# Will this change to a Trainium2 kernel pass its check?

The kernel runs 3 model parts in a row (wan, longf, mobilellm) on the 8 cores of one Trainium2 chip. It is written with Tile and Bass and kept as a source tree under src/, which a build step joins into one file. The check builds it, runs it in the instruction-level simulator with the race detector on, and compares the outputs with a reference. The source before the change passes.

## The change

~~~diff
--- a/src/common/stream.py
+++ b/src/common/stream.py
@@ -2,16 +2,24 @@
 from src.common.types import BF16
 SLOT = 4608
 SLOTS, MORE = 10, 3
+PIECE = 1536
 def ring_bufs(stages, more_from):
     return [Buf("ring", (128, SLOT), BF16, stages[0], stages[-1], copies=SLOTS), Buf("ring_more", (128, SLOT), BF16, more_from, stages[-1], copies=MORE)]
 class Load:
     def __init__(self, name, *parts):
-        self.name, self.parts = name, parts
+        self.name, self.parts = name, [piece for part in parts for piece in _pieces(*part)]
     def issue(self, tc, slot, sem):
         with tc.tile_critical(done={(sem, 16 * len(self.parts)): [slot]}):
-            for where, cols, src in self.parts:
+            for where, cols, rows, src in self.parts:
                 dst = view(slot, *where)
-                tc.nc.sync.dma_start(out=dst if cols is None else dst[:, :, cols], in_=src).then_inc(sem, 16)
+                if rows is not None:
+                    dst = dst[:, rows, :] if cols is None else dst[:, rows, cols]
+                tc.nc.sync.dma_start(out=dst, in_=src).then_inc(sem, 16)
+def _pieces(where, cols, src):
+    if len(where[2]) == 1:
+        return [(where, cols, None, src)]
+    k, step = where[2][0], max(1, PIECE // src.shape[2])
+    return [(where, cols, slice(a, min(k, a + step)), src[:, a:min(k, a + step), :]) for a in range(0, k, step)]
 class Stream:
     def __init__(self, tc, arena, loads, grow_at):
         self.tc, self.arena, self.loads = tc, arena, list(loads)
~~~

## Review

Nothing has been read yet. The change splits weight loads into pieces of at most 1536 columns and scales the semaphore target to 16 per piece. This look asks how the stream file issues loads, which semaphores it uses and what waits on the slots.

~~~text
$ cat -n src/common/stream.py | sed -n '1,80p'
1	from src.common.arena import Buf
2	from src.common.types import BF16
3	SLOT = 4608
4	SLOTS, MORE = 10, 3
5	def ring_bufs(stages, more_from):
6	    return [Buf("ring", (128, SLOT), BF16, stages[0], stages[-1], copies=SLOTS), Buf("ring_more", (128, SLOT), BF16, more_from, stages[-1], copies=MORE)]
7	class Load:
8	    def __init__(self, name, *parts):
9	        self.name, self.parts = name, parts
10	    def issue(self, tc, slot, sem):
11	        with tc.tile_critical(done={(sem, 16 * len(self.parts)): [slot]}):
12	            for where, cols, src in self.parts:
13	                dst = view(slot, *where)
14	                tc.nc.sync.dma_start(out=dst if cols is None else dst[:, :, cols], in_=src).then_inc(sem, 16)
15	class Stream:
16	    def __init__(self, tc, arena, loads, grow_at):
17	        self.tc, self.arena, self.loads = tc, arena, list(loads)
18	        self.issued, self.slots = 0, {}
19	        self.sems = [tc.alloc_semaphore(f"ring{i}") for i in range(SLOTS + MORE)]
20	        self.order, turn = [], 0
21	        names = [load.name for load in self.loads]
22	        for n in range(len(names)):
23	            at = n - names.index(grow_at)
24	            joined = at >= 0 and at % (SLOTS + MORE) < MORE
25	            self.order.append(SLOTS + at % (SLOTS + MORE) if joined else turn % SLOTS)
26	            turn += not joined
27	    def ahead(self, n=1):
28	        for _ in range(min(n, len(self.loads) - self.issued)):
29	            load, place = self.loads[self.issued], self.order[self.issued]
30	            slot = self.arena.next("ring" if place < SLOTS else "ring_more")
31	            load.issue(self.tc, slot, self.sems[place])
32	            self.issued += 1
33	            self.slots[load.name] = slot
34	    def hold(self, net, t):
35	        here = net.local("held")
36	        with self.tc.tile_critical(done={(here, 1): []}):
37	            self.tc.nc.sync.wait_ge(t.line.recv, t.arrive)
38	            self.tc.nc.sync.nop().then_inc(here, 1)
39	    def get(self, name, off=0, parts=128, shape=None):
40	        while name not in self.slots:
41	            self.ahead()
42	        return view(self.slots[name], off, parts, shape)
43	def view(slot, off, parts, shape):
44	    n = 1
45	    for d in shape:
46	        n *= d
47	    assert off + n <= SLOT, (off, shape)
48	    flat = slot[0:parts, off:off + n]
49	    return flat if len(shape) == 1 else flat.rearrange("p (a b) -> p a b", a=shape[0])
50	def tall(src, cols):
51	    return src.rearrange("(k p) n -> p k n", p=128)[:, :, cols]
~~~

Load.issue puts all DMAs on the sync queue inside one tile_critical whose done target is 16 per part, and hold() puts a wait on the same sync engine. This look asks where Load, Stream, ahead, hold and get are used over src.

~~~text
$ grep -rnE 'Load\(|Stream\(|\.ahead\(|\.hold\(|tall\(|ring_bufs|\.parts\b|\.issue\(|stream\.get' src
src/wan/proj.py:9:        w = ctx.stream.get(f"{weight}.{i // 3}", shape=(12, 384))
src/wan/proj.py:62:        w = ctx.stream.get(f"{weight}.{c}", shape=(12, 384))
src/wan/reduce.py:12:            w, at = ctx.stream.get(f"{weight}.{m // 6}", shape=(6, 768)), 128 * (m % 6)
src/wan/cross.py:17:            w = ctx.stream.get(f"w_cq.{i // 3}", shape=(12, 384))
src/wan/layer.py:10:    ctx.stream.ahead(3)
src/wan/layer.py:12:    ctx.stream.ahead(4)
src/wan/layer.py:15:    ctx.stream.ahead(3)
src/wan/layer.py:88:    ctx.stream.hold(net, ctx.arrivals[-1])
src/wan/source.py:11:    wk, wv = ctx.stream.get("w_ckv", shape=(12, COLS)), ctx.stream.get("w_ckv", 12 * COLS, shape=(12, COLS))
src/wan/plan.py:58:    out = [Load("w_mod_a", ((0, 128, (12, 384)), None, tall(ins["wan_w_mod"], bass.ds(rank * 384, 384))))]
src/wan/plan.py:60:        out.append(Load(f"{w}.{c}", ((0, 128, (12, n)), None, tall(ins["wan_" + w], slice(384 * c, 384 * c + n)))))
src/wan/plan.py:66:        out.append(Load(f"w_mod_b.{c}", ((0, 128, (12, 384)), None, tall(ins["wan_w_mod"], at))))
src/wan/plan.py:67:    out.append(Load("w_ckv", ((0, 128, (12, 192)), None, tall(ins["wan_w_ck"], slice(0, 192))),
src/wan/plan.py:68:                    ((12 * 192, 128, (12, 192)), None, tall(ins["wan_w_cv"], slice(0, 192)))))
src/wan/plan.py:74:                out.append(Load(f"{w}.{c}", ((0, 128, (6, 768)), None, tall(ins["wan_" + w], slice(768 * c, 768 * c + 768)))))
src/wan/plan.py:80:        out.append(Load(f"w_down.{c}", ((0, 128, (17, 256)), None, tall(down[0:17 * 128, :], cols)),
src/wan/mod.py:21:        w = ctx.stream.get(slot, shape=(12, 384))
src/wan/ffn.py:41:        w = ctx.stream.get(f"w_up.{c}", shape=(12, n))
src/wan/ffn.py:57:        w, last = ctx.stream.get(slot, shape=(17, 256)), ctx.stream.get(slot, 17 * 256, 64, (256,))
src/mobilellm/plan.py:34:        Load("m_q", ((0, 128, (9, 512)), None, tall(w["q"], slice(0, 512)))),
src/mobilellm/plan.py:35:        Load("m_qkv", (b, slice(0, 64), tall(w["q"], slice(512, 576))), (b, slice(64, 256), tall(w["k"], slice(0, 192))),
src/mobilellm/plan.py:36:             (b, slice(256, 448), tall(w["v"], slice(0, 192)))),
src/mobilellm/plan.py:37:        Load("m_o", ((0, 128, (4, D)), None, tall(w["o"][0:512, :], slice(0, D)))),
src/mobilellm/plan.py:38:        Load("m_o_last", ((0, 64, (D,)), None, w["o"][512:576, :])),
src/mobilellm/plan.py:42:            out.append(Load(f"m_{n}.{c}", ((0, 128, (9, 512)), None, tall(w[n], slice(512 * c, 512 * c + 512)))))
src/mobilellm/plan.py:44:        out.append(Load(f"m_down.{c}", ((0, 128, (12, 384)), None, tall(w["down"], slice(384 * c, 384 * c + 384)))))
src/mobilellm/sublayer.py:13:    w, last = ctx.stream.get("m_o", shape=(4, D)), ctx.stream.get("m_o_last", 0, 64, (D,))
src/mobilellm/sublayer.py:60:            w = ctx.stream.get(f"m_{n}.{c}", shape=(9, 512))
src/mobilellm/sublayer.py:73:        w = ctx.stream.get(f"m_down.{c}", shape=(12, WIDTH))
src/mobilellm/qkv.py:27:    wb = ctx.stream.get("m_qkv", shape=(9, 448))
src/mobilellm/qkv.py:31:    wa = ctx.stream.get("m_q", shape=(9, 512))
src/schedule.py:7:from src.common.stream import Stream, ring_bufs
src/schedule.py:26:    arena = Arena(sbuf, [*ring_bufs(stages, "w_cross"), *consts.bufs(stages), *wan_plan.bufs(), *longf_plan.bufs(stages[0]), *mobilellm_plan.bufs(stages[0])], stages)
src/schedule.py:32:        ctx.stream = Stream(tc, arena, wan_plan.loads(ins, ctx.rank) + longf_plan.loads(ins) + mobilellm_plan.loads(ins), "w_up.4")
src/schedule.py:44:            ctx.stream.ahead(99)
src/common/stream.py:5:def ring_bufs(stages, more_from):
src/common/stream.py:9:        self.name, self.parts = name, parts
src/common/stream.py:11:        with tc.tile_critical(done={(sem, 16 * len(self.parts)): [slot]}):
src/common/stream.py:12:            for where, cols, src in self.parts:
src/common/stream.py:31:            load.issue(self.tc, slot, self.sems[place])
(51 lines in all)
~~~

The stream file imports Buf from src/common/arena.py, is handed its arena as an argument and takes its semaphores from tc. This look asks what docs state about tile_critical, DMA queue depth and semaphore limits.

~~~text
$ grep -rnE 'tile_critical|queue depth|ring.*(entries|descriptors)|outstanding|semaphore.*(max|limit|range)' docs
(library or docs, not printed)
~~~

The docs grep pointed to docs/trainium-docs/programming-models/02-tile.md, lines 118 to 175, on the critical section and its done argument; the src grep gave Load users in src/wan/plan.py and src/mobilellm/plan.py. This look asks what rules done= puts on counts and semaphores.

~~~text
$ cat -n docs/trainium-docs/programming-models/02-tile.md | sed -n '116,190p'
(library or docs, not printed)
~~~

The src grep put Load constructions in src/wan/plan.py at lines 58 to 80, with shapes of twelve, six and seventeen row blocks. This look asks the complete part tuples there, above all those with a flat shape or a column slice.

~~~text
$ cat -n src/wan/plan.py | sed -n '40,100p'
40	        Buf("st", (128, 8), F32, s, "w_down", copies=6),
41	        Buf("mixT", (128, 6, 128), BF16, "w_att", "w_up", copies=2),
42	        Buf("x1", (128, KT, 128), BF16, "w_att", "w_ln2", copies=2), Buf("x2", (128, KT, 128), BF16, "w_cross", "w_up", copies=2),
43	        Buf("part", (128, 4, 128), BF16, "w_att", "l_qkv", copies=6),
44	        Buf("in_o", (128, 4, 128), BF16, "w_q", "w_cross", copies=6),
45	        Buf("in_co", (128, 4, 128), BF16, "w_att", "w_up", copies=6),
46	        Buf("in_down", (128, 4, 128), BF16, "w_ln2", "l_qkv", copies=6),
47	        Buf("cqT", (128, 6, 128), BF16, "w_att", "w_ln2", copies=2), Buf("csq", (128, 6, 128), BF16, "w_att", "w_cross", copies=1),
48	        Buf("cstat", (128, 1), F32, s, "w_down", copies=2), Buf("cstat_in", (128, 1), F32, s, "w_down", copies=2),
49	        Buf("rc", (128, 1), F32, s, "w_down", copies=2),
50	        Buf("mean", (128, 128), F32, "w_ln2", "w_up", copies=2), Buf("rstd", (128, 128), F32, "w_ln2", "w_up", copies=2),
51	        Buf("sq2", (128, KT, 128), BF16, "w_ln2", "w_up"),
52	        Buf("h2T", (128, KT, 128), BF16, "w_ln2", "w_up", copies=2),
53	        Buf("hid", (128, UP_TILES, T), BF16, "w_up", "w_down"),
54	        Buf("x3T", (128, KT, T), BF16, "w_down", "l_qkv"), Buf("x3b", (128, 8, 6, 32), BF16, "w_down", "l_att"),
55	        Buf("y_rows", (128, 2, 1536), BF16, "w_out", "m_out"),
56	    ]
57	def loads(ins, rank):
58	    out = [Load("w_mod_a", ((0, 128, (12, 384)), None, tall(ins["wan_w_mod"], bass.ds(rank * 384, 384))))]
59	    def tall12(w, c, n=384):
60	        out.append(Load(f"{w}.{c}", ((0, 128, (12, n)), None, tall(ins["wan_" + w], slice(384 * c, 384 * c + n)))))
61	    for w in ("w_k", "w_v", "w_q"):
62	        for c in range(2):
63	            tall12(w, c)
64	    for c in range(2):
65	        at = bass.ds(rank * 768 + 3072 + 384 * c, 384)
66	        out.append(Load(f"w_mod_b.{c}", ((0, 128, (12, 384)), None, tall(ins["wan_w_mod"], at))))
67	    out.append(Load("w_ckv", ((0, 128, (12, 192)), None, tall(ins["wan_w_ck"], slice(0, 192))),
68	                    ((12 * 192, 128, (12, 192)), None, tall(ins["wan_w_cv"], slice(0, 192)))))
69	    for w in ("w_o", "w_cq", "w_co"):
70	        for c in range(2):
71	            if w == "w_cq":
72	                tall12(w, c)
73	            else:
74	                out.append(Load(f"{w}.{c}", ((0, 128, (6, 768)), None, tall(ins["wan_" + w], slice(768 * c, 768 * c + 768)))))
75	    for c in range(6):
76	        tall12("w_up", c, min(384, FF_OWN - 384 * c))
77	    down = ins["wan_w_down"]
78	    for c in range(6):
79	        cols = slice(256 * c, 256 * c + 256)
80	        out.append(Load(f"w_down.{c}", ((0, 128, (17, 256)), None, tall(down[0:17 * 128, :], cols)),
81	                        ((17 * 256, 64, (256,)), None, down[17 * 128:FF_OWN, cols])))
82	    return out
~~~

The src grep put Load constructions in src/mobilellm/plan.py at lines 34 to 44, one of them with three column-sliced parts and one with a flat shape. This look asks the whole of those tuples and the value of b.

~~~text
$ cat -n src/mobilellm/plan.py | sed -n '1,60p'
1	from src.common.arena import Buf
2	from src.common.stream import Load, tall
3	from src.common.types import BF16, F32
4	from src.mobilellm.config import D, FF_TILES, HEADS, KEYS, KT, KV_WIDTH, SEEN, T
5	STAGES = ["m_in", "m_qkv", "m_att", "m_o", "m_norm", "m_ff", "m_down", "m_out"]
6	def bufs(start):
7	    return [
8	        Buf("m_vrows", (18, 128), BF16, start, "w_up"), Buf("m_vcols", (128, 18), F32, "w_up", "m_norm"),
9	        Buf("m_edge", (128, 3), F32, start, "w_up"), Buf("m_mask", (128, KEYS), BF16, "w_up", "m_att"),
10	        Buf("m_cs", (128, 2, 32), BF16, start, "m_qkv"),
11	        Buf("l_yb", (128, 5, 6, 32), BF16, "l_down", "m_att"),
12	        Buf("m_in", (128, 4, 6, 32), BF16, "w_kv", "m_in"), Buf("m_rows", (128, SEEN), BF16, "w_kv", "m_o"),
13	        Buf("m_sq", (128, 4, 6, 32), BF16, "m_in", "m_in"), Buf("m_rstd", (128, T), F32, "m_in", "m_in"),
14	        Buf("m_u", (128, 6, T), BF16, "m_in", "m_in"), Buf("m_hT", (128, KT, T), BF16, "m_in", "m_ff"),
15	        Buf("m_t1", (128, 12, 64), F32, "m_qkv", "m_qkv"), Buf("m_t2", (128, 12, 64), F32, "m_qkv", "m_qkv"),
16	        Buf("m_qk", (128, 12, 64), BF16, "m_qkv", "m_qkv"),
17	        Buf("m_q", (128, HEADS, T), BF16, "w_up", "m_att"),
18	        Buf("m_kv", (128, KV_WIDTH), BF16, "w_up", "m_att"), Buf("m_kv_in", (128, KV_WIDTH), BF16, start, "m_att", copies=3),
19	        Buf("m_p", (128, KEYS), BF16, "m_att", "m_att", copies=3), Buf("m_pT", (128, 4, 3, T), BF16, "m_att", "m_att", copies=2),
20	        Buf("m_st", (128, 4), F32, start, "m_out", copies=6),
21	        Buf("m_mix", (128, 5, T), BF16, "m_att", "m_o"),
22	        Buf("m_part", (128, 1, 384), BF16, "m_o", "m_down", copies=3),
23	        Buf("m_in_o", (128, 1, 384), BF16, "l_down", "m_o", copies=3), Buf("m_in_d", (128, 1, 384), BF16, "m_o", "m_down", copies=3),
24	        Buf("m_x1", (128, D), F32, "m_o", "m_out"), Buf("m_n", (128, D), BF16, "m_o", "m_norm"),
25	        Buf("m_ss", (128, 5), F32, start, "m_out"),
26	        Buf("m_gate", (128, 4, T), BF16, "m_ff", "m_ff", copies=2), Buf("m_hid", (128, FF_TILES, T), BF16, "m_ff", "m_down"),
27	        Buf("m_y", (128, D), BF16, "m_down", "m_out"), Buf("m_hold", (128, 4, 384), BF16, "m_qkv", "m_out", copies=2), Buf("m_both", (128, 2, 4, 384), BF16, "w_out", "m_out"),
28	        Buf("m_share", (128, 384), BF16, "m_down", "m_out"),
29	    ]
30	def loads(ins):
31	    w = {n: ins["mobilellm_w_" + n] for n in ("q", "k", "v", "o", "gate", "up", "down")}
32	    b = (0, 128, (9, 448))
33	    out = [
34	        Load("m_q", ((0, 128, (9, 512)), None, tall(w["q"], slice(0, 512)))),
35	        Load("m_qkv", (b, slice(0, 64), tall(w["q"], slice(512, 576))), (b, slice(64, 256), tall(w["k"], slice(0, 192))),
36	             (b, slice(256, 448), tall(w["v"], slice(0, 192)))),
37	        Load("m_o", ((0, 128, (4, D)), None, tall(w["o"][0:512, :], slice(0, D)))),
38	        Load("m_o_last", ((0, 64, (D,)), None, w["o"][512:576, :])),
39	    ]
40	    for c in range(3):
41	        for n in ("gate", "up"):
42	            out.append(Load(f"m_{n}.{c}", ((0, 128, (9, 512)), None, tall(w[n], slice(512 * c, 512 * c + 512)))))
43	    for c in range(3):
44	        out.append(Load(f"m_down.{c}", ((0, 128, (12, 384)), None, tall(w["down"], slice(384 * c, 384 * c + 384)))))
45	    return out
~~~

The docs lines say done= values count from section entry and an increment that the body itself makes on a listed semaphore waits for the previous section's count; src/wan/plan.py builds dynamic-offset sources with bass.ds, and src/mobilellm/plan.py has three column-sliced parts of one (9, 448) slot. This look asks how schedule.py builds and drives the stream and what rank is.

~~~text
$ cat -n src/schedule.py | sed -n '1,80p'
1	from src.common import consts
2	from src.common.arena import Arena, Banks
3	from src.common.context import Ctx
4	from src.common.exchange import Net
5	from src.common.order import chain
6	from src.common.rank0 import store
7	from src.common.stream import Stream, ring_bufs
8	from src.common.tables import Tables
9	from src.common.types import BF16
10	from src.longf import handover as longf_handover
11	from src.longf import layer as longf
12	from src.longf import output as longf_output
13	from src.longf import plan as longf_plan
14	from src.longf import qkv as longf_qkv
15	from src.longf import start as longf_start
16	from src.mobilellm import handover as mobilellm_handover
17	from src.mobilellm import layer as mobilellm
18	from src.mobilellm import plan as mobilellm_plan
19	from src.mobilellm import start as mobilellm_start
20	from src.wan import layer as wan
21	from src.wan import output as wan_output
22	from src.wan import plan as wan_plan
23	def run(tc, ins, outs, sbuf, psum):
24	    nc = tc.nc
25	    stages = wan_plan.STAGES + longf_plan.STAGES + mobilellm_plan.STAGES
26	    arena = Arena(sbuf, [*ring_bufs(stages, "w_cross"), *consts.bufs(stages), *wan_plan.bufs(), *longf_plan.bufs(stages[0]), *mobilellm_plan.bufs(stages[0])], stages)
27	    ctx = Ctx(nc, tc, ins, outs, arena, Banks(psum))
28	    ctx.net, ctx.tables = Net(tc), Tables(nc)
29	    holds = [nc.dram_tensor(f"y{i}_hold", shape, BF16) for i, shape in enumerate(([1024, 1536], [640, 768]))]
30	    with tc.manual_schedule():
31	        ctx.rank = nc.partition_id()
32	        ctx.stream = Stream(tc, arena, wan_plan.loads(ins, ctx.rank) + longf_plan.loads(ins) + mobilellm_plan.loads(ins), "w_up.4")
33	        ctx.consts = consts.Consts(ctx)
34	        handed = []
35	        rest = wan.run(ctx, lambda c: (longf_qkv.halo_buffers(c), mobilellm.clear_first(c)), lambda: (longf_start.fetches(ctx), mobilellm_start.fetches(ctx)),
36	                chain(longf.prepare(ctx), mobilellm.prepare(ctx)), lambda: handed.append(longf_handover.send(ctx)))
37	        mobilellm.clear_shares(ctx)
38	        longf.run(ctx, handed[0], chain(rest, wan_output.rows(ctx)), lambda: handed.append(mobilellm_handover.send_columns(ctx)))
39	        longf_output.rows(ctx)
40	        rows = mobilellm_handover.send_rows(ctx)
41	        h = mobilellm_handover.columns(ctx, handed[1])
42	        held = wan_output.send(ctx, holds[0]), longf_output.send(ctx, holds[1])
43	        def stores():
44	            ctx.stream.ahead(99)
45	            for i, t in enumerate(held):
46	                ctx.net.land(t, nc.sync)
47	                store(ctx, outs[i][:, :], holds[i][:, :])
48	        mobilellm.run(ctx, h, rows, stores)
49	        mobilellm.store_rows(ctx)
50	    ctx.net.retire(nc.sync, *list(ctx.net.open))
~~~

Inside the manual_schedule region at src/schedule.py line 30, the default scheduler keeps each engine's written order. Hazards opened: ring counts exceeding a limit, slicing the bass.ds sources twice, a consumer of an unlisted piece, sync blocking on more queued DMAs, and slot reuse with several writers. The stream allocates one ring semaphore per slot at src/common/stream.py line 19. This look asks whether any other line of src touches ring semaphores, the order list or the slots table, or fixes a count of DMAs.

~~~text
$ grep -rnE '\.sems\b|\.order\b|\.slots\b|\.issued\b|ring[0-9_{\"]|then_inc|wait_ge|sem_clear|16 \*' src
src/wan/cross.py:2:from src.common.order import pipeline
src/wan/layer.py:1:from src.common.order import drain, play
src/wan/attention.py:2:from src.common.order import pipeline
src/wan/ffn.py:48:        filled_and_kept(ctx, "up", units, dict(pe=[ctx.stream.slots[f"w_up.{c}"], h], act=[vec.cols]), [hid])
src/mobilellm/layer.py:2:from src.common.order import drain, play
src/mobilellm/attention.py:2:from src.common.order import pipeline
src/schedule.py:5:from src.common.order import chain
src/schedule.py:7:from src.common.stream import Stream, ring_bufs
src/schedule.py:26:    arena = Arena(sbuf, [*ring_bufs(stages, "w_cross"), *consts.bufs(stages), *wan_plan.bufs(), *longf_plan.bufs(stages[0]), *mobilellm_plan.bufs(stages[0])], stages)
src/common/stream.py:5:def ring_bufs(stages, more_from):
src/common/stream.py:6:    return [Buf("ring", (128, SLOT), BF16, stages[0], stages[-1], copies=SLOTS), Buf("ring_more", (128, SLOT), BF16, more_from, stages[-1], copies=MORE)]
src/common/stream.py:11:        with tc.tile_critical(done={(sem, 16 * len(self.parts)): [slot]}):
src/common/stream.py:14:                tc.nc.sync.dma_start(out=dst if cols is None else dst[:, :, cols], in_=src).then_inc(sem, 16)
src/common/stream.py:18:        self.issued, self.slots = 0, {}
src/common/stream.py:19:        self.sems = [tc.alloc_semaphore(f"ring{i}") for i in range(SLOTS + MORE)]
src/common/stream.py:20:        self.order, turn = [], 0
src/common/stream.py:25:            self.order.append(SLOTS + at % (SLOTS + MORE) if joined else turn % SLOTS)
src/common/stream.py:28:        for _ in range(min(n, len(self.loads) - self.issued)):
src/common/stream.py:29:            load, place = self.loads[self.issued], self.order[self.issued]
src/common/stream.py:30:            slot = self.arena.next("ring" if place < SLOTS else "ring_more")
src/common/stream.py:31:            load.issue(self.tc, slot, self.sems[place])
src/common/stream.py:32:            self.issued += 1
src/common/stream.py:33:            self.slots[load.name] = slot
src/common/stream.py:37:            self.tc.nc.sync.wait_ge(t.line.recv, t.arrive)
src/common/stream.py:38:            self.tc.nc.sync.nop().then_inc(here, 1)
src/common/stream.py:40:        while name not in self.slots:
src/common/stream.py:42:        return view(self.slots[name], off, parts, shape)
src/common/exchange.py:55:                nc.gpsimd.wait_ge(after.line.recv, after.arrive)
src/common/exchange.py:63:            nc.gpsimd.nop().then_inc(posted, 1)
src/common/exchange.py:69:            engine.wait_ge(t.line.recv, t.arrive)
src/common/exchange.py:71:            engine.nop().then_inc(here, 1)
src/common/exchange.py:78:                engine.wait_ge(t.line.sent, t.leave)
src/common/exchange.py:80:            engine.nop().then_inc(gone, 1)
src/common/fetch.py:3:    with ctx.tc.tile_critical(done={(sem, 16 * len(pairs)): tiles}):
src/common/fetch.py:5:            engine.dma_start(out=dst, in_=src).then_inc(sem, 16)
src/common/pipeline.py:9:            last.then_inc(filled, 1)
src/common/pipeline.py:10:            nc.scalar.wait_ge(filled, u + 1)
src/common/pipeline.py:11:            keep().then_inc(kept, 1)
src/longf/layer.py:1:from src.common.order import play
src/longf/attention.py:2:from src.common.order import pipeline
~~~

The grep over src showed no line outside stream.py that touches a ring semaphore; the docs grep pointed to 05-dma-engines.md line 131, on HWDGE ordering. This look asks how a DMA's increment is divided and whether queue order limits more DMAs.

~~~text
$ cat -n docs/trainium-docs/engines/05-dma-engines.md | sed -n '128,172p'
(library or docs, not printed)
~~~

Load.issue uses source slices with bass.ds offsets built at src/wan/plan.py lines 58 and 65. This look asks which library stubs define AP slicing and shape, and what they say of a dynamic slice that is sliced again.

~~~text
$ grep -rnE 'class (AP|AccessPattern|DynSlice)|def __getitem__|[Dd]ynSlice.*(again|twice|once|already)|dynamic.*(slice|offset).*(again|twice|once|already)' lib/concourse
(library or docs, not printed)
~~~

The docs lines say a DMA adds its 16 piecemeal and the full 16 per DMA means landed. The library grep pointed to lib/concourse/ap.pyi lines 14 and 92. This look asks what slicing of a dynamic AP allows.

~~~text
$ cat -n lib/concourse/ap.pyi | sed -n '10,89p'
(library or docs, not printed)
~~~

The stub types a slice of an AP as an AP and its shape as a tuple of ints, and hold and the loads keep their traced order on sync. Open questions are any simulator limit on semaphore counts or queued DMAs, and slicing of the register-offset sources. This call asks whether the changed kernel passes the check.

## Verdict

1. The change cuts each two-dimensional part of a ring load into row pieces of at most 1536 columns in total, one sync DMA each. self.parts becomes the piece list.
2. Coverage: range(0, k, step) with min(k, a + step) cuts slot and source by the same rows. (9, 448) in src/mobilellm/plan.py gives steps 24, 8 and 8, so pieces 1, 2 and 2. Flat parts pass unchanged. No gap, no overlap.
3. Counts: stream.py line 11 lists 16 * len(self.parts), which now counts pieces, so the reader's wait covers every DMA. 05-dma-engines.md says only the full 16 per DMA means landed; m_qkv is 16 * 5 = 80. The src grep for then_inc, wait_ge and ring names shows no other count on a ring semaphore.
4. Slot reuse: for a section with done=, 02-tile.md lines 153 to 157 hold each body instruction behind earlier work on its tensors, and an increment that the body itself makes on a listed semaphore behind the count of the section before. One semaphore stays with one slot (lines 25 and 30).
5. Queue order: inside the manual_schedule region (schedule.py line 30) the default scheduler keeps each engine's traced order; pieces stand where the one DMA stood, and hold is unmoved.
6. Weighed as open: bass.ds sources sliced again (ap.pyi gives an AP), and a limit on counts or queued DMAs. Likely harmless: passes.

Forecast: passes.

## The check

~~~text
tile_stack_wan_longf_mobilellm.py: 49 modules, 1952 lines
Relative error of output 0 in the simulator: 4.532e-03
Relative error of output 1 in the simulator: 6.809e-03
Relative error of output 2 in the simulator: 7.194e-03
1 passed
~~~

## What the pass rests on

The changed kernel passed, so the open points on sliced register-offset sources and on limits did not fire. The listed count of 16 per piece appears to carry most of the safety. This look asks which library files describe RaceCondition and SemaphoreRace, and thus what an early wait should raise.

~~~text
$ grep -rnE 'SemaphoreRace|RaceCondition' lib/concourse
(library or docs, not printed)
~~~

A second key at the full count beside an early key for the slot would keep the section's total true. This look asks whether the docs say how the race detector judges a wait met by increments of several DMAs in flight.

~~~text
$ grep -rnE 'SemaphoreRace|RaceCondition|race detector' docs
(library or docs, not printed)
~~~

The library grep pointed to lib/concourse/race_detector.pyi lines 41 to 141 as the home of RaceCondition and its subclass SemaphoreRace; the docs grep showed no rule for several DMAs on one semaphore. This look asks what that stub says of waits met by unordered increments.

~~~text
$ cat -n lib/concourse/race_detector.pyi | sed -n '40,119p'
(library or docs, not printed)
~~~

The stub lists SemaphoreRace as a kind of RaceCondition, but those lines did not show its rule for a wait met by several unordered increments. The listed value that releases a slot now stands for one to five DMAs. This call asks whether readers released after the first 16 increments are caught, and by which message.

In the issue method on line 12 of the changed src/common/stream.py, the done value 16 * len(self.parts) makes each reader of a slot wait until every piece has landed. The pieces of one load can be in flight together on one ring semaphore, so its first 16 increments need not all come from one piece. With the slot listed at 16 and the full total kept under a key without tiles, the section still adds its largest value, so the build should accept it. The matmuls should then wait for 16 alone, which should fail as a SemaphoreRace, or otherwise as a data race on the slot.

~~~diff
--- a/src/common/stream.py
+++ b/src/common/stream.py
@@ -9,7 +9,7 @@
     def __init__(self, name, *parts):
         self.name, self.parts = name, [piece for part in parts for piece in _pieces(*part)]
     def issue(self, tc, slot, sem):
-        with tc.tile_critical(done={(sem, 16 * len(self.parts)): [slot]}):
+        with tc.tile_critical(done={(sem, 16 * len(self.parts)): [], (sem, 16): [slot]}):
             for where, cols, rows, src in self.parts:
                 dst = view(slot, *where)
                 if rows is not None:
~~~

The build accepts the kernel, and the simulator's race detector stops it with a SemaphoreRace on a ring semaphore, because a wait for 16 can be met by increments of different piece DMAs in flight.

~~~text
tile_stack_wan_longf_mobilellm.py: 49 modules, 1952 lines
E   concourse.bass_interp.WorkerRaceCondition: Worker process crashed during simulation: 1 (exit code 1), 2 (exit code 1), 3 (exit code 1), 4 (exit code 1), 5 (exit code 1), 6 (exit code 1), 7 (exit code 1), 8 (exit code 1)
E   Worker 1 raised bass_rust.SemaphoreRace: PE (I-28272) waits for semaphore $101 ring0 >= 16, which can be met by SP (I-165) (incremented it to 16) and also by SP (I-167) (incremented it to 48): on hardware the wait may pass after either.
E   (The other workers' errors are in this exception's `raised`, and on stderr.)
1 failed
~~~

## Why

In src/common/stream.py, Load.issue lists each slot at 16 * len(self.parts). The change makes parts the list of pieces, so that value counts the DMAs that issue starts on the slot's ring semaphore, and the changed kernel passed. The break kept that total under a key without tiles and listed the slot at 16. Worker 1 then raised SemaphoreRace: PE's wait for ring0 >= 16 could be met by SP's increment to 16 and also by the one to 48. The runs do not isolate row coverage, slot reuse or sync order.

In these runs, the kernel held where a slot was listed at 16 times the DMAs its load started, and failed where slots were listed at 16 while further DMAs of the same load incremented the semaphore.

Read before the verdict: src/common/stream.py:1-80, docs/trainium-docs/programming-models/02-tile.md:116-190, src/wan/plan.py:40-100, src/mobilellm/plan.py:1-60, src/schedule.py:1-80, docs/trainium-docs/engines/05-dma-engines.md:128-172, lib/concourse/ap.pyi:10-89.
